# Will this change to a Trainium2 kernel pass its check?

The kernel runs 3 model parts in a row (internvit, dcn, santa) on the 8 cores of one Trainium2 chip. It is written with Tile and Bass and kept as a source tree under src/, which a build step joins into one file. The check builds it, runs it in the instruction-level simulator with the race detector on, and compares the outputs with a reference. The source before the change passes.

## The change

~~~diff
--- a/src/common/flow.py
+++ b/src/common/flow.py
@@ -18,8 +18,8 @@
         self.done, self.lanes, self.section, self.loads = done, lanes, section, {}
         for name, lane in lanes.items():
             setattr(self, name, lane)
-    def load(self, lane, sem, out, in_):
-        lane.eng.dma_start(out=out, in_=in_).then_inc(sem, 16)
+    def load(self, lane, sem, out, in_, **how):
+        lane.eng.dma_start(out=out, in_=in_, **how).then_inc(sem, 16)
         self.loads[sem] = self.loads.get(sem, 0) + 16
         return (sem, self.loads[sem], self.section)
     def finish(self, mark, *tensors):
--- a/src/common/stream.py
+++ b/src/common/stream.py
@@ -16,19 +16,23 @@
             if i == part:
                 return self.slot(key)[:, at : at + a * b].rearrange("p (a b) -> p a b", a=a)
             at += a * b
-    def issue(self, flow, upto, credit=None):
+    def issue(self, flow, upto, credit=None, fine=False):
         flow.sp.wait(credit)
         last = self.keys.index(upto)
         while self.next <= last:
             key = self.keys[self.next]
-            for part, (src, _) in enumerate(self.loads[key]):
-                self.marks[key] = flow.load(flow.sp, self.sems[self.slots[key]], self.view(key, part), src)
+            for part, (src, (a, b)) in enumerate(self.loads[key]):
+                out, sem = self.view(key, part), self.sems[self.slots[key]]
+                if not fine:
+                    self.marks[key] = flow.load(flow.sp, sem, out, src)
+                for i in range(a if fine else 0):
+                    self.marks[key] = flow.load(flow.sp, sem, out[:, i, :], src[:, i, :], max_dma_last_dim=512)
             flow.finish(self.marks[key], self.slot(key))
             self.next += 1
-    def behind_sends(self, flow, upto):
+    def behind_sends(self, flow, upto, **how):
         m = flow.pool.tick(flow.pool.eng.memset(self.beat[:], 0.0))
         flow.finish(m, self.beat)
-        self.issue(flow, upto, m)
+        self.issue(flow, upto, m, **how)
     def ready(self, lane, key):
         lane.wait(self.marks[key])
 
--- a/src/internvit/attend.py
+++ b/src/internvit/attend.py
@@ -22,8 +22,6 @@
         f.dve.wait(m)
         self.free[u] = f.dve.tick(nc.vector.tensor_reduce(v.mneg[:, s % 2, qb, 64:65], buf[:], AX.XY, ALU.max, negate=True))
         self.units += 1
-    def projected(self, f):
-        return (f.pe.sem, f.pe.n, f.pe.section)
     def max_row(self, f, s):
         half, h = STAGES[s]
         v, nc = self.v, self.k.nc
--- a/src/internvit/enter.py
+++ b/src/internvit/enter.py
@@ -6,19 +6,18 @@
 def run(k, v, att):
     pp = k.arena.pp
     with k.flows.section("vit_attention") as f:
-        k.stream.issue(f, "c0")
-        k.spid = k.nc.sync.partition_id()
+        k.stream.issue(f, "down3")
         turn, proj = Turn(k, f, v), Project(k, f, v)
         vbank = [pp[2][:, i, :].rearrange("p (b c) -> p b c", b=4) for i in range(2)]
+        rows_of_bias(k, f, v)
         turn.block(2)
         turn.block(3)
-        rows_of_bias(k, f, v)
         proj.lift()
         xa = [turn.out[i] for i in range(2, 4)]
         k0, q, k1 = pp[1][:, 0, :], pp[1][:, 1, :], pp[3][:, 0, :]
-        proj.heads(1, 0, k0, xa)
         turn.block(4)
         turn.block(5)
+        proj.heads(1, 0, k0, xa)
         proj.heads(0, 0, q, xa)
         turn.block(6)
         turn.block(7)
@@ -33,21 +32,21 @@
         f.pe.wait(proj.spreadable)
         proj.values(0, vbank[0], xa, 0)
         att.max_unit(f, 0, 0, [proj.done[1, 0, 0], proj.done[0, 0, 0], proj.done[1, 1, 0], proj.columns])
+        att.max_unit(f, 0, 1, [turned, proj.copied[1, 1]])
         proj.values(0, vbank[0], xa, 1)
-        att.max_unit(f, 0, 1, [turned, proj.copied[1, 1]])
+        att.max_unit(f, 0, 2)
         proj.values(1, vbank[1], xb, 0)
-        att.max_unit(f, 0, 2)
+        att.max_unit(f, 0, 3)
         proj.values(1, vbank[1], xb, 1)
-        att.max_unit(f, 0, 3)
-        f.pe.wait(proj.done[0, 0, 0], proj.copied[0, 0])
-        proj.heads(0, 1, q, xb)
-        proj.close(0, 1, q)
         att.max_row(f, 0)
         f.pe.wait(proj.done["v", 1], proj.done["v", 0])
-        projected = att.projected(f)
-        att.mixfree = [proj.copied[1, 0], proj.copied[0, 1]]
-        att.ready = {1: [proj.done[1, 0, 1], proj.done[0, 0, 1], proj.done[1, 1, 1]], 2: [proj.done[0, 1, 0]], 3: [proj.done[0, 1, 1]]}
-        att.stage(f, 0, True)
+        att.mixfree = [proj.copied[1, 0], None]
+        att.ready[1] = [proj.done[1, 0, 1], proj.done[0, 0, 1], proj.done[1, 1, 1]]
+        f.pe.wait(proj.done[0, 0, 0], proj.copied[0, 0])
+        half = lambda i: lambda: proj.heads(0, 1, q, xb, range(4 * i, 4 * i + 4))
+        att.stage(f, 0, True, between={5: [half(0)], 6: [half(1), lambda: proj.close(0, 1, q)]})
+        att.mixfree[1] = proj.copied[0, 1]
+        att.ready.update({2: [proj.done[0, 1, 0]], 3: [proj.done[0, 1, 1]]})
         att.stage(f, 1, True, v.mixa)
         att.stage(f, 2, True, v.mixa)
         last = att.read[att.blocks - 1]
@@ -55,8 +54,8 @@
         f.finish(att.exps[att.blocks - 1], pp[2])
         f.finish(att.row[3], v.qa, pp[0], pp[3])
         f.finish(last, pp[1], v.qa, v.ka, v.va, v.pT, k.c.ident)
-        f.finish(projected, v.xnT)
-        f.finish(att.read[0], v.srall, v.lift, k.c.invs, k.c.inv)
+        f.finish(proj.closed[0, 1], v.xnT)
+        f.finish(att.read[8], v.srall, v.lift, k.c.invs, k.c.inv)
         f.finish(proj.done[0, 1, 1], v.rsb, v.raw)
         f.finish(proj.done["v", 1], v.rscol)
         f.finish(proj.const, v.head, v.tail, k.c.rest, k.c.turn)
--- a/src/internvit/half_b.py
+++ b/src/internvit/half_b.py
@@ -16,7 +16,7 @@
 def run(k, v, m, att):
     pp = k.arena.pp
     with k.flows.section("vit_half_b") as f:
-        k.stream.behind_sends(f, "su0")
+        k.stream.behind_sends(f, "c1")
         xt, xb = prepare(k, f, v, m, pp[3][:, 1, :].bitcast(BF16).rearrange("p (k q) -> p k q", k=8))
         a = Half(k, f, v, m, "A", pp[0][:, 1, 0:128], f.dve)
         banks = [pair[:, 0, 0:256].rearrange("p (k q) -> p k q", k=4) for pair in (pp[0], pp[3])]
--- a/src/internvit/ln1.py
+++ b/src/internvit/ln1.py
@@ -14,28 +14,30 @@
     k.nc.scalar.preload_act_table_set(LOG_EXP)
     k.apid = k.nc.scalar.partition_id()
     xl = f.load(f.act, k.sems.own[0], v.xl[:], x[bass.ds(k.apid * P, P), :])
+    issued = f.act.tick(k.nc.scalar.copy(v.mr[:, 2:3], k.c.turn[:]))
+    f.finish(issued, k.c.turn)
     for i, n in enumerate(("g_a", "b_a")):
         f.load(f.act, k.sems.early, v.gb[:, i, :], ins[cfg.N + n].rearrange("(p j) -> p j", p=P))
     for b, n in enumerate("qkv"):
         e = f.load(f.act, k.sems.early, v.brow[0:1, b, :], ins[cfg.N + "b_" + n].rearrange("(o c) -> o c", o=1))
-    issued = f.act.tick(k.nc.scalar.copy(v.mr[:, 2:3], k.c.turn[:]))
-    f.finish(issued, k.c.turn)
     quarter(0)
+    f.sp.wait(issued)
     weights = [f.load(f.sp, k.sems.w[b], v.wraw[:, b], ins[cfg.N + "w_" + n].rearrange("(p j) c -> p j c", p=P)) for b, n in enumerate("qkv")]
     for mark in weights:
         f.finish(mark, v.wraw)
-    f.sp.wait(issued)
     for i in range(1, 4):
         quarter(i)
     f.finish(k.late.load(f, f.sp, k.sems.late), v.pk1)
     return xl, e, weights, issued
 def own_rows(k, v):
-    pairs = k.ins[cfg.N + "x"][0:384, :].rearrange("(n t) c -> t n c", t=2)
     x = k.ins[cfg.N + "x"]
+    pairs = x[0:384, :].rearrange("(n t) c -> t n c", t=2)
+    with k.flows.section("vit_first_loads") as f:
+        k.stream.issue(f, "up0")
     with k.flows.section("vit_own") as f:
-        pid = k.nc.gpsimd.partition_id()
+        k.spid = k.nc.sync.partition_id()
         for at, n, rows in ((0, 24, pairs[1]), (24, 24, pairs[0]), (48, 16, x[384:512, :]), (64, 64, x[512:1024, :])):
-            own = f.load(f.pool, k.sems.own[1], v.xo[at : at + n, :], rows[bass.ds(pid * n, n), :])
+            own = f.load(f.sp, k.sems.own[1], v.xo[at : at + n, :], rows[bass.ds(k.spid * n, n), :])
         f.finish(own, v.xo)
 def padding(k, v):
     with k.flows.section("vit_padding") as f:
@@ -46,12 +48,13 @@
         xl, e, weights, issued = start_loads(k, f, v)
         zeroed = f.dve.tick(nc.vector.memset(v.bsel[:], 0.0))
         f.finish(f.dve.tick(nc.vector.memset(v.lift[:], 0.0)), v.lift)
+        fixed_parts(k, f, v)
         warm(k, pp[1][:, 0, :], 16)
         turn = Turn(k, f, v)
         f.pe.wait(v.loaded[0])
         turn.block(0)
         turn.block(1)
-        warm(k, pp[1][:, 0, :], 24)
+        warm(k, pp[1][:, 0, :], 40)
         f.dve.wait(statistics_of(k, f, v.st6, v.xl, 2, xl))
         m = aggregate(k, f, [v.mr[:, 0:2]], [v.st6[:]])
         f.act.wait(m)
@@ -77,16 +80,15 @@
         f.finish(m, v.sr, v.mr, v.t9, v.lnv, v.xl, v.st6, c.eps6, pp[2])
         f.finish(t, c.ident, c.ones, pp[1])
         scale_weights(f, bsel, *weights)
-        fixed_parts(k, f, v)
         for b, pair in ((0, pp[0]), (1, pp[3])):
             f.finish(turn.out[b], v.xnT, pair)
 def fixed_parts(k, f, v):
-    for part, value, tensors in ((v.va[:, 0, :, 64:128], 1.0, ()), (v.va[:, 1, :, 0:64], 1.0, (v.va,)), (v.mneg[:], 0.0, (v.mneg,))):
+    parts = ((v.va[:, 0, :, 64:128], 1.0, ()), (v.va[:, 1, :, 0:64], 1.0, (v.va,)), (v.mneg[:], 0.0, (v.mneg,)))
+    parts += ((v.ka[64:128, :, :], 1.0, (v.ka,)), (v.qa[64:128, :, :], 0.0, (v.qa,)))
+    for part, value, tensors in parts:
         m = f.pool.tick(k.nc.gpsimd.memset(part, value))
         f.pool.wait(m)
         f.finish(m, *tensors)
-    for t, value in ((v.ka, 1.0), (v.qa, 0.0)):
-        f.finish(f.dve.tick(k.nc.vector.memset(t[64:128, :, :], value)), t)
 class Turn:
     def __init__(self, k, f, v):
         self.k, self.f, self.v = k, f, v
--- a/src/internvit/mlp.py
+++ b/src/internvit/mlp.py
@@ -7,7 +7,7 @@
     nc, pp = k.nc, k.arena.pp
     k.pid = nc.vector.partition_id()
     with k.flows.section("vit_mlp_a") as f:
-        k.stream.behind_sends(f, "sd0")
+        k.stream.behind_sends(f, "su2")
         nc.scalar.preload_act_table_set(GELU)
         b = Half(k, f, v, m, "B", pp[3][:, 1, 0:128], f.dve)
         up = Up(k, f, m, "A")
--- a/src/internvit/qkv.py
+++ b/src/internvit/qkv.py
@@ -23,7 +23,7 @@
         f.finish(m, v.ws, v.wraw, v.gain)
 class Project:
     def __init__(self, k, f, v):
-        self.k, self.f, self.v, self.done, self.copied = k, f, v, {}, {}
+        self.k, self.f, self.v, self.done, self.copied, self.closed = k, f, v, {}, {}, {}
         rows = v.srall[:].rearrange("p r c -> p (r c)")
         self.halves = [rows[:, cfg.HALF * h : cfg.HALF * (h + 1)].rearrange("p (n t) -> p t n", t=2) for h in range(2)]
     def rows(self, half, b):
@@ -59,7 +59,7 @@
         f, v, nc = self.f, self.v, self.k.nc
         s = slice(half * cfg.HALF, (half + 1) * cfg.HALF)
         f.pe.wait(self.const)
-        m = f.pe.tick(nc.tensor.matmul(bank, v.lift[:, P * i : P * (i + 1)], self.halves[half], start=False, stop=True))
+        m = self.closed[i, half] = f.pe.tick(nc.tensor.matmul(bank, v.lift[:, P * i : P * (i + 1)], self.halves[half], start=False, stop=True))
         out, a = (v.qa, v.ka)[i], slice(64, P)
         f.dve.wait(m, self.spreadable)
         self.done[i, half, 0] = f.dve.tick(nc.vector.tensor_mul(out[0:64, 0, s], bank[0:64, :], v.rsb[0:64, half, :]))
--- a/src/santa/mlp.py
+++ b/src/santa/mlp.py
@@ -7,7 +7,7 @@
 def run_up(k, s, b, c):
     pp, nc = k.arena.pp, k.nc
     with k.flows.section("santa_up") as f:
-        k.stream.behind_sends(f, "sd3")
+        k.stream.behind_sends(f, "sd3", fine=True)
         for p in (b, c):
             p.within(f)
         norm = Norm(k, f, s, spread(k, f, s, pp[2], b.evacuate), pp[2])
--- a/src/schedule.py
+++ b/src/schedule.py
@@ -24,8 +24,8 @@
 def internvit(k, line, v, m, d, s, att):
     ln1.statistics(k, v, lambda f, *ready: qkv.scale_weights(k, f, v, *ready))
     line.gather((v.srall[0 : ln1.ROWS], v.sr[0 : ln1.ROWS], "R p c -> S p R c"))
+    ln1.own_rows(k, v)
     enter.run(k, v, att)
-    ln1.own_rows(k, v)
     enter.to_owners(line, v.mixa, v.gotA)
     line.settle()
     half_b.run(k, v, m, att)
~~~

## Review

The change moves weight loads, memsets, own-row loads and attention pieces. How do Flow.load, finish and the lane waits count semaphores and release tiles?

~~~text
$ cat -n src/common/flow.py | sed -n '1,50p'
1	from contextlib import contextmanager
2	ENGINES = ("pe", "act", "dve", "pool", "sp")
3	SETS = 3
4	class Lane:
5	    def __init__(self, eng, sem, section):
6	        self.eng, self.sem, self.section, self.n, self.seen = eng, sem, section, 0, {}
7	    def tick(self, ins):
8	        ins.then_inc(self.sem, 1)
9	        self.n += 1
10	        return (self.sem, self.n, self.section)
11	    def wait(self, *marks):
12	        for mark in marks:
13	            if mark is not None and mark[2] == self.section and self.seen.get(id(mark[0]), 0) < mark[1]:
14	                self.seen[id(mark[0])] = mark[1]
15	                self.eng.wait_ge(mark[0], mark[1])
16	class Flow:
17	    def __init__(self, done, lanes, section):
18	        self.done, self.lanes, self.section, self.loads = done, lanes, section, {}
19	        for name, lane in lanes.items():
20	            setattr(self, name, lane)
21	    def load(self, lane, sem, out, in_):
22	        lane.eng.dma_start(out=out, in_=in_).then_inc(sem, 16)
23	        self.loads[sem] = self.loads.get(sem, 0) + 16
24	        return (sem, self.loads[sem], self.section)
25	    def finish(self, mark, *tensors):
26	        self.done.setdefault(mark[:2], []).extend(t[:] for t in tensors)
27	    def end(self, *tensors, lanes=ENGINES):
28	        for name in lanes:
29	            if self.lanes[name].n:
30	                self.finish((self.lanes[name].sem, self.lanes[name].n), *tensors)
31	class Flows:
32	    def __init__(self, tc):
33	        nc = tc.nc
34	        self.tc, self.count = tc, 0
35	        self.engines = dict(pe=nc.tensor, act=nc.scalar, dve=nc.vector, pool=nc.gpsimd, sp=nc.sync)
36	        shared = dict(pool=tc.alloc_semaphore("pool"), sp=None)
37	        self.sems = [shared | {e: tc.alloc_semaphore(f"{e}{i}") for e in ENGINES[:3]} for i in range(SETS)]
38	    @contextmanager
39	    def section(self, name):
40	        sems = self.sems[self.count % SETS]
41	        self.count += 1
42	        done = {}
43	        flow = Flow(done, {e: Lane(self.engines[e], sems[e], self.count) for e in ENGINES}, self.count)
44	        with self.tc.tile_critical(name=name, done=done):
45	            yield flow
46	            for lane in flow.lanes.values():
47	                if lane.n:
48	                    done.setdefault((lane.sem, lane.n), [])
49	            for sem, n in flow.loads.items():
50	                done.setdefault((sem, n), [])
~~~

Stream.issue records one mark per key, and Lane.wait skips marks of other sections, so section counts matter; Flows.section rotates three semaphore sets with pool shared. In what order does src/schedule.py run the sections that the change reorders?

~~~text
$ cat -n src/schedule.py | sed -n '1,80p'
1	import concourse.bass as bass
2	from src.common import consts
3	from src.common.types import P
4	from src.dcn import cross0, cross1, finish, weights
5	from src.internvit import enter, half_b, ln1, qkv
6	from src.internvit import mlp as vmlp
7	from src.internvit.attend import Attend
8	from src.outputs import store
9	from src.santa import config as santa
10	from src.santa import mlp as smlp
11	from src.santa.down import reduce
12	from src.setup import arrivals, setup
13	SEMS = 30
14	def run(k):
15	    v, m, d, s = setup(k)
16	    pp, tiles = k.arena.pp, arrivals(v, m, d, s)
17	    att = Attend(k, v, (pp[0], pp[3]), [pp[2][:, i, :] for i in range(2)], [pp[1][:, i, :] for i in range(2)])
18	    ln1.padding(k, v)
19	    consts.make(k)
20	    with k.x.line(SEMS, [t[:] for t in tiles]) as line:
21	        internvit(k, line, v, m, d, s, att)
22	        dcn(k, line, m, d, s)
23	        tokens(k, line, m, d, s)
24	def internvit(k, line, v, m, d, s, att):
25	    ln1.statistics(k, v, lambda f, *ready: qkv.scale_weights(k, f, v, *ready))
26	    line.gather((v.srall[0 : ln1.ROWS], v.sr[0 : ln1.ROWS], "R p c -> S p R c"))
27	    enter.run(k, v, att)
28	    ln1.own_rows(k, v)
29	    enter.to_owners(line, v.mixa, v.gotA)
30	    line.settle()
31	    half_b.run(k, v, m, att)
32	    line.to_sibling(m.hA[:, 1], m.hA[:, 0])
33	    enter.to_owners(line, v.mixb, v.gotB)
34	    line.settle()
35	    vmlp.first(k, v, m, lambda f: weights.fold(k, f), lambda f: small_loads(k, f, d, s))
36	    line.to_sibling(m.hB[:, 1], m.hB[:, 0])
37	    line.settle()
38	    line.to_sibling(m.gA[:], m.sA[:])
39	    vmlp.second_up(k, m)
40	    vmlp.total_a(k, m)
41	    first, *rest = [(p.yT, getattr(m, "y0A" + p.name), "R p j q -> S p R j q") for p in d.parts]
42	    line.gather(first)
43	    line.gather(*rest)
44	def dcn(k, line, m, d, s):
45	    a, b, c = d.parts
46	    x1 = lambda p: line.gather((p.x1all, p.x1h, "R p m c -> S p R m c"))
47	    d2 = lambda p: (p.d2got, p.d2p, "R p s c -> s p R c")
48	    st = lambda p: (p.stall[0 : p.rows], p.st[0 : p.rows], "R p b c -> S p R b c")
49	    h2 = lambda p: (p.h2all, p.h2, "R p c -> S p R c")
50	    cross0.run(k, d, m)
51	    x1(a), line.swap(d2(a)), x1(c)
52	    cross1.run_a(k, d, m)
53	    line.gather(h2(a)), line.gather(st(a)), x1(b)
54	    finish.run_a(k, d, m, s)
55	    line.gather((s.st3all[0 : a.rows], d.st3[0 : a.rows], "R p b c -> S p R b c"))
56	    for i in range(2):
57	        line.gather((s.yall[:, i], d.y1T[:, i], "R p t -> S p R t"))
58	    tokens_sent = line.keep_count()
59	    line.swap(d2(b), d2(c))
60	    others = cross1.others(k, d, m, s)
61	    line.to_sibling(m.gB[:], m.sB[:])
62	    line.settle(tokens_sent)
63	    vmlp.total_b(k, m)
64	    smlp.run_up(k, s, *others)
65	    line.gather(*(tile(p) for tile in (st, h2) for p in (b, c)))
66	def small_loads(k, f, d, s):
67	    b_down = k.ins[santa.N + "b_down"]
68	    weights.load_columns(k, f, d)
69	    own = [(s.bd[:, P * i : P * i + P], b_down[bass.ds(k.spid * P + 1024 * i, P)]) for i in range(2)]
70	    f.finish(weights.load_rows(k, f, d, *own), s.bd)
71	def rows(s, p):
72	    every = s.every1[p.name]
73	    return lambda r: every[0 : p.rows, r], p.y1[0 : p.rows], every
74	def own_rows(s, m, half):
75	    every = s.every0[half]
76	    return lambda r: every[:, r], getattr(m, "y0r" + half)[:], every
77	def tokens(k, line, m, d, s):
78	    a, b, c = d.parts
79	    line.to_first(own_rows(s, m, "A"))
80	    smlp.own_rows(k, s, m)
~~~

The attention pieces now receive a between argument. How does src/internvit/attend.py use mixfree and read?

~~~text
$ cat -n src/internvit/attend.py | sed -n '1,80p'
1	from src.internvit import config as cfg
2	from src.common.types import ACT, ALU, AX, P
3	STAGES = [(0, 0), (0, 1), (1, 0), (1, 1)]
4	RING = 4
5	UNITS_AT = (0, 1, 3, 4)
6	class Attend:
7	    def __init__(self, k, v, maxbufs, scorebanks, mixbanks):
8	        self.k, self.v, self.maxbufs, self.scorebanks, self.mixbanks = k, v, maxbufs, scorebanks, mixbanks
9	        self.units, self.free = 0, [None, None]
10	        self.exps, self.summed = {}, {}
11	        self.blocks, self.read = 0, {}
12	        self.row, self.mixfree, self.ready = {}, [None, None], {}
13	    def max_unit(self, f, s, qb, after=()):
14	        half, h = STAGES[s]
15	        v, nc = self.v, self.k.nc
16	        u = self.units % 2
17	        buf, q = self.maxbufs[u], half * cfg.HALF + qb * P
18	        f.pe.wait(self.free[u], *after)
19	        for j in range(2):
20	            ins = nc.tensor.matmul(buf[:, j, :], v.qa[:, h, q : q + P], v.ka[:, h, 512 * j : 512 * j + 512], start=True, stop=True)
21	        m = f.pe.tick(ins)
22	        f.dve.wait(m)
23	        self.free[u] = f.dve.tick(nc.vector.tensor_reduce(v.mneg[:, s % 2, qb, 64:65], buf[:], AX.XY, ALU.max, negate=True))
24	        self.units += 1
25	    def projected(self, f):
26	        return (f.pe.sem, f.pe.n, f.pe.section)
27	    def max_row(self, f, s):
28	        half, h = STAGES[s]
29	        v, nc = self.v, self.k.nc
30	        u = self.units % 2
31	        buf = self.maxbufs[u][:, 0, :]
32	        f.pe.wait(self.free[u], self.free[1 - u])
33	        for qb in range(4):
34	            ins = nc.tensor.matmul(buf[0:72, qb * P : (qb + 1) * P], v.mneg[:, s % 2, qb, :], self.k.c.ident[:], start=True, stop=True)
35	        m = self.rowed = f.pe.tick(ins)
36	        f.dve.wait(m)
37	        self.free[u] = self.row[s] = f.dve.tick(nc.vector.tensor_copy(v.qa[64:65, h, half * cfg.HALF : (half + 1) * cfg.HALF], buf[64:65, 0:512]))
38	        self.units += 1
39	    def score(self, f, s, kb):
40	        half, h = STAGES[s]
41	        v, nc = self.v, self.k.nc
42	        n = self.blocks
43	        f.pe.wait(self.row[s], self.exps.get(n - 2))
44	        bank = self.scorebanks[n % 2]
45	        m = f.pe.tick(nc.tensor.matmul(bank, v.ka[:, h, kb * P : (kb + 1) * P], v.qa[:, h, half * cfg.HALF : (half + 1) * cfg.HALF], start=True, stop=True))
46	        f.act.wait(m, self.read.get(n - RING))
47	        self.exps[n] = f.act.tick(nc.scalar.activation(v.pT[:, n % RING, :], bank, ACT.Exp, scale=cfg.SCALE))
48	        self.blocks += 1
49	    def mix(self, f, s, kb):
50	        h = STAGES[s][1]
51	        v, nc = self.v, self.k.nc
52	        n = self.blocks - 1 - (self.last - kb)
53	        f.pe.wait(self.exps[n], self.mixfree[s % 2] if kb == 0 else None)
54	        self.read[n] = f.pe.tick(nc.tensor.matmul(self.mixbanks[s % 2], v.va[:, h, kb, :], v.pT[:, n % RING, :], start=kb == 0, stop=kb == 7))
55	    def invert(self, f, s, step):
56	        h = STAGES[s][1]
57	        v, nc = self.v, self.k.nc
58	        a, z = slice(64 * h, 64 * h + 64), slice(64 - 64 * h, P - 64 * h)
59	        rc = v.rc[a, :]
60	        if step == 0:
61	            f.act.wait(self.summed[s])
62	            self.log = f.act.tick(nc.scalar.activation(rc, self.mixbanks[s % 2][z, :], ACT.Ln))
63	        else:
64	            f.act.wait(self.log)
65	            self.inverse = f.act.tick(nc.scalar.activation(rc, rc, ACT.Exp, scale=-1.0))
66	    def divide(self, f, s, out):
67	        h = STAGES[s][1]
68	        v, nc = self.v, self.k.nc
69	        a = slice(64 * h, 64 * h + 64)
70	        f.dve.wait(self.inverse, self.summed[s])
71	        halves = lambda ap: ap.rearrange("p (t n) -> p t n", t=2)
72	        mix, rc = halves(self.mixbanks[s % 2][a, :]), halves(v.rc[a, :])
73	        if STAGES[s][0]:
74	            pieces = [(out[a, :].rearrange("p (n t) -> p t n", t=2), lambda ap: ap)]
75	        else:
76	            cores = out[a, :].rearrange("p (s q) -> p s q", s=8)
77	            by_core = lambda t: lambda ap: ap[:, t, 0:192].rearrange("p (s q) -> p s q", s=8)
78	            rest = lambda ap: ap[:, :, 192:256].rearrange("p t (s q) -> p s q t", s=8)
79	            pieces = [(cores[:, :, 0:24], by_core(1)), (cores[:, :, 24:48], by_core(0))]
80	            pieces.append((cores[:, :, 48:64].rearrange("p s (q t) -> p s q t", t=2), rest))
~~~

Project is used by the attention section through heads, lift, close and values. Which banks, engines and marks do these use in src/internvit/qkv.py, and what does heads accept as its last argument?

~~~text
$ cat -n src/internvit/qkv.py | sed -n '1,80p'
1	from src.internvit import config as cfg
2	from src.internvit.ln1 import ROWS
3	from src.common.pe import accumulate
4	from src.common.types import ACT, ALU, P
5	def lift_rows(k):
6	    return k.arena.pp[2][0:ROWS, 1, 0:384]
7	def rows_of_bias(k, f, v):
8	    nc, c, out = k.nc, k.c, lift_rows(k)
9	    for j in range(cfg.KB):
10	        nc.tensor.matmul(out, v.bsel[:, j, :], v.wraw[:, :, j, :], start=j == 0, stop=False)
11	    m = f.pe.tick(nc.tensor.matmul(out, c.pos[0:1, :], v.brow[0:1, :, :], start=False, stop=False))
12	    f.finish(m, v.wraw, v.bsel, v.brow, c.pos)
13	def scale_weights(k, f, v, bsel, *weights):
14	    nc = k.nc
15	    f.act.wait(bsel, *weights)
16	    f.dve.wait(bsel, *weights)
17	    for j in range(cfg.KB):
18	        if j < 2:
19	            a = nc.scalar.activation(v.ws[:, :, j, :], v.wraw[:, :, j, :], ACT.Identity, scale=v.gain[:, j : j + 1])
20	        else:
21	            d = nc.vector.tensor_scalar(v.ws[:, :, j, :], v.wraw[:, :, j, :], v.gain[:, j : j + 1], None, ALU.mult)
22	    for m in (f.act.tick(a), f.dve.tick(d)):
23	        f.finish(m, v.ws, v.wraw, v.gain)
24	class Project:
25	    def __init__(self, k, f, v):
26	        self.k, self.f, self.v, self.done, self.copied = k, f, v, {}, {}
27	        rows = v.srall[:].rearrange("p r c -> p (r c)")
28	        self.halves = [rows[:, cfg.HALF * h : cfg.HALF * (h + 1)].rearrange("p (n t) -> p t n", t=2) for h in range(2)]
29	    def rows(self, half, b):
30	        return self.halves[half][:, b // 2, P * (b % 2) : P * (b % 2) + P]
31	    def lift(self):
32	        f, v, nc, c, out = self.f, self.v, self.k.nc, self.k.c, lift_rows(self.k)
33	        for j in range(cfg.KB):
34	            ins = nc.tensor.matmul(out, c.neg[:], v.ws[:, :, j, :], start=False, stop=j == cfg.KB - 1)
35	        m = f.pe.tick(ins)
36	        f.dve.wait(m)
37	        nc.vector.tensor_copy(v.head[0:ROWS, :], out)
38	        m = f.dve.tick(nc.vector.tensor_scalar(v.tail[0:ROWS, :], out, c.rest[0:ROWS, :], None, ALU.mult))
39	        f.dve.wait(m)
40	        self.const = f.dve.tick(nc.vector.scalar_tensor_tensor(v.lift[0:ROWS, :], v.head[0:ROWS, :], c.turn[0:ROWS, :], v.tail[0:ROWS, :], ALU.mult, ALU.add))
41	    def inverses(self, banks, columns):
42	        f, v, nc, c = self.f, self.v, self.k.nc, self.k.c
43	        for half in range(2):
44	            m = f.pe.tick(nc.tensor.matmul(banks[half], c.invs[:], self.halves[half], start=True, stop=True))
45	            f.act.wait(m)
46	            self.spreadable = f.act.tick(nc.scalar.copy(v.rsb[:, half, :], banks[half]))
47	        for b in range(8):
48	            ins = nc.tensor.matmul(columns[:, b : b + 1], self.rows(b // 4, b % 4), c.inv[:], start=True, stop=True)
49	        m = f.pe.tick(ins)
50	        f.dve.wait(m)
51	        self.columns = f.dve.tick(nc.vector.tensor_copy(v.rscol[:], columns[:, 0:8]))
52	    def heads(self, i, half, bank, xt, blocks=range(cfg.KB)):
53	        f, v, nc = self.f, self.v, self.k.nc
54	        s = slice(half * cfg.HALF, (half + 1) * cfg.HALF)
55	        f.pe.wait(*xt)
56	        for j in blocks:
57	            nc.tensor.matmul(bank, v.ws[:, i, j, :], v.xnT[:, j, s], start=j == 0, stop=False)
58	    def close(self, i, half, bank):
59	        f, v, nc = self.f, self.v, self.k.nc
60	        s = slice(half * cfg.HALF, (half + 1) * cfg.HALF)
61	        f.pe.wait(self.const)
62	        m = f.pe.tick(nc.tensor.matmul(bank, v.lift[:, P * i : P * (i + 1)], self.halves[half], start=False, stop=True))
63	        out, a = (v.qa, v.ka)[i], slice(64, P)
64	        f.dve.wait(m, self.spreadable)
65	        self.done[i, half, 0] = f.dve.tick(nc.vector.tensor_mul(out[0:64, 0, s], bank[0:64, :], v.rsb[0:64, half, :]))
66	        f.act.wait(m)
67	        raw = v.raw[a, 2 * half + i, :]
68	        self.copied[i, half] = f.act.tick(nc.scalar.copy(raw, bank[a, :]))
69	        f.pool.wait(self.copied[i, half], self.spreadable)
70	        self.done[i, half, 1] = f.pool.tick(nc.gpsimd.tensor_tensor(out[0:64, 1, s], raw, v.rsb[a, half, :], ALU.mult))
71	    def values(self, half, bank, xt, part):
72	        f, v, nc = self.f, self.v, self.k.nc
73	        f.pe.wait(*xt, self.const)
74	        for b in (2 * part, 2 * part + 1):
75	            p = half * 4 + b
76	            terms = [(v.xnT[:, j, p * P : (p + 1) * P], v.ws[:, 2, j, :]) for j in range(cfg.KB)]
77	            ins = accumulate(self.k, bank[:, b, :], terms + [(self.rows(half, b), v.lift[:, 2 * P :])])
78	        m = f.pe.tick(ins)
79	        if part:
80	            f.act.wait(m, self.columns)
~~~

Closing bank q inside stage 0 must precede mix into the same bank. How do the stage lines place between, max units and rows?

~~~text
$ cat -n src/internvit/attend.py | sed -n '80,103p'
80	            pieces.append((cores[:, :, 48:64].rearrange("p s (q t) -> p s q t", t=2), rest))
81	        for to, part in pieces:
82	            ins = nc.vector.tensor_mul(to, part(mix), part(rc))
83	        self.mixfree[s % 2] = f.dve.tick(ins)
84	    def stage(self, f, s, ahead, before=None, between=None, late=0):
85	        if before is not None:
86	            self.invert(f, s - 1, 0)
87	        for kb in range(cfg.KB):
88	            self.last = kb
89	            self.score(f, s, kb)
90	            if before is not None and kb == 0:
91	                self.invert(f, s - 1, 1)
92	            if ahead and kb in UNITS_AT:
93	                self.max_unit(f, s + 1, UNITS_AT.index(kb), self.ready.get(s + 1, ()))
94	            if before is not None and kb == late:
95	                self.divide(f, s - 1, before)
96	            for work in (between or {}).get(kb, ()):
97	                work()
98	            if kb == cfg.KB - 1 and ahead:
99	                self.max_row(f, s + 1)
100	            if kb:
101	                self.mix(f, s, kb - 1)
102	        self.mix(f, s, cfg.KB - 1)
103	        self.summed[s] = self.read[self.blocks - 1]
~~~

Stream slots and key order decide what the changed issue points c0 to down3, up0, su0 to c1 and sd0 to su2 overwrite. Which lines of src/setup.py plan the stream?

~~~text
$ cat -n src/setup.py | sed -n '1,34p'
1	from types import SimpleNamespace
2	from src.common.params import Pack
3	from src.dcn import config as dcn
4	from src.dcn import plan as dplan
5	from src.dcn.parts import PARTS, Part
6	from src.internvit import config as vit
7	from src.internvit import plan as vplan
8	from src.santa import config as santa
9	from src.santa import plan as splan
10	SLOTS = [*range(19), 0, 12, 9]
11	def setup(k):
12	    sem, ins = k.tc.alloc_semaphore, k.ins
13	    some = lambda name, n: [sem(f"{name}{i}") for i in range(n)]
14	    k.sems = SimpleNamespace(x=some("x", 4), own=some("own", 2), w=some("w", 3), early=sem("early"), late=sem("late"), tail=sem("tail"), rows=sem("rows"))
15	    k.stream.plan(vit.loads(ins) + dcn.loads(ins) + santa.loads(ins), SLOTS)
16	    place, over = k.arena.place, k.arena.over_slots
17	    v, m, d, s = place("vit", vplan.ENTER), place("mlp", vplan.MLP), place("dcn", dplan.PLACES), place("santa", splan.PLACES)
18	    more = [(d, place("dcn2", dplan.LATER)), (d, over("dcn3", dplan.OVER_UP, 2, 4)), (d, over("dcn4", dplan.OVER_C0, 10)), (d, over("dcn5", dplan.OVER_H2, 2, 4)), (d, over("dcn6", dplan.OVER_WO, 1))]
19	    more += [(s, place("santa2", splan.OVER_Y)), (s, over("santa3", splan.OVER_UP, 2, 4))]
20	    more += [(s, over(f"santa_{n}", places, n)) for n, places in splan.OVER_SLOTS.items()]
21	    for layer, tensors in more:
22	        vars(layer).update(vars(tensors))
23	    for n in ("y2a", "y2b", "every2a", "every2b"):
24	        setattr(s, n, [getattr(s, n + i) for i in "01"])
25	    d.parts = [Part(d, *p) for p in PARTS]
26	    s.every0, s.every1 = ({p: getattr(s, n + p) for p in parts} for n, parts in (("every0", "AB"), ("every1", "ABC")))
27	    k.stream.beat = v.beat
28	    v.xs = [getattr(v, f"xs{i}") for i in range(4)]
29	    k.late = Pack(k, vit.LATE, v.pk1, v.cols1, v.cols1b)
30	    k.tail = Pack(k, dcn.COLUMNS + santa.COLUMNS, d.pk2, d.cols2)
31	    return v, m, d, s
32	def arrivals(v, m, d, s):
33	    parts = [getattr(p, n) for n in ("yT", "x1all", "d2got", "stall", "h2all") for p in d.parts]
34	    return [v.srall, v.gotA, v.gotB, *(getattr(m, n + h) for n in "hg" for h in "AB"), *parts, s.st3all, s.yall, *s.every0.values(), *s.every1.values(), s.got0, s.got1, *s.every2a, *s.every2b]
~~~

SLOTS gives 0 to 18 and then 0, 12 and 9. Does src/santa/mlp.py wait for su3 and sd0 in the section that now issues them?

~~~text
$ cat -n src/santa/mlp.py | sed -n '1,50p'
1	import concourse.bass as bass
2	from src.dcn.rows import turn_own
3	from src.common.pe import turn
4	from src.common.types import BF16, P
5	from src.santa.down import down
6	from src.santa.up import Norm, spread, up
7	def run_up(k, s, b, c):
8	    pp, nc = k.arena.pp, k.nc
9	    with k.flows.section("santa_up") as f:
10	        k.stream.behind_sends(f, "sd3")
11	        for p in (b, c):
12	            p.within(f)
13	        norm = Norm(k, f, s, spread(k, f, s, pp[2], b.evacuate), pp[2])
14	        banks = [pp[i // 2][:, i % 2, :].rearrange("p (m q) -> p m q", m=2) for i in range(4)]
15	        between = {2: [b.turn], 3: [c.statistics, b.statistics], 5: [c.keep, b.keep]}
16	        between[10] = [lambda: b.total(b.kept), lambda: c.total(c.kept), b.hidden, c.hidden]
17	        hid, done = up(k, f, s, norm, banks, between)
18	        blocks = s.yall[:].rearrange("p m r t -> p (m r) t")
19	        for i in range(2):
20	            m = f.dve.tick(nc.vector.tensor_copy(s.res[:, i : i + 1, :], blocks[:, bass.ds((k.pid % 2) * 8 + k.pid // 2 + 4 * i, 1), :]))
21	        f.finish(m, s.res, s.yall)
22	        f.finish(norm.last, pp[2], s.mv, s.st3all)
23	        f.finish(norm.h[15], s.tt, s.rs, k.c.eps5)
24	        f.finish(hid, pp[0], pp[1], s.hid, k.tail.cols)
25	        f.finish(c.summed, pp[3])
26	        f.finish(done, s.h, *(k.stream.slot(f"su{j}") for j in range(4)))
27	        f.end(k.c.identf, k.c.ident, lanes=("pe",))
28	def own_rows(k, s, vm):
29	    with k.flows.section("vit_rows") as f:
30	        f.finish(turn_own(k, f, vm.y0B, vm.y0rB, s.every0["B"], k.arena.pp[2][:, 0, :]), k.arena.pp[2])
31	def run_down(k, s, i):
32	    pp = k.arena.pp
33	    with k.flows.section(f"santa_down{i}") as f:
34	        z, out = down(k, f, s, i, [pp[j // 2][:, j % 2, :] for j in range(4)])
35	        for m in out:
36	            f.finish(m, pp[0], pp[1])
37	        f.finish(z, s.hid, *(k.stream.slot(f"sd{j}") for j in range(4)))
38	def token_rows(k, s):
39	    pp, nc = k.arena.pp, k.nc
40	    with k.flows.section("santa_tokens") as f:
41	        for n in range(4):
42	            b, g = n // 2, n % 2
43	            bank = pp[n // 2][:, n % 2, :].bitcast(BF16)[0:96, :]
44	            blocks = [s.yall[:, j % 2, j // 2, 96 * b : 96 * b + 96] for j in range(8 * g, 8 * g + 8)]
45	            t = f.pe.tick(turn(k, [bank[:, P * i : P * i + P] for i in range(8)], blocks))
46	            lane, copy = ((f.dve, nc.vector.tensor_copy), (f.act, nc.scalar.copy))[n % 2]
47	            lane.wait(t)
48	            m = lane.tick(copy(s.every1["A"][0:96, b, 1024 * g : 1024 * g + 1024], bank))
49	            f.finish(m, s.every1["A"], pp[0], pp[1])
50	        f.finish(t, s.yall, k.c.ident)
~~~

The setup lines showed the slot list but not the keys beside it. Do the readers of the su weights in src/santa/up.py wait on the stream mark in their own section?

~~~text
$ cat -n src/santa/up.py | sed -n '1,52p'
1	from src.santa import config as cfg
2	from src.common.norm import aggregate, inverse_root
3	from src.common.types import ACT, ALU, GELU, P
4	def spread(k, f, s, bank, beside):
5	    nc, c = k.nc, k.c
6	    m = aggregate(k, f, [s.mv[0:96, b, :] for b in range(2)], [s.st3all[0:96, :, b, :] for b in range(2)])
7	    r = inverse_root(k, f, s.rs[0:96], s.mv[0:96, :, 1], c.eps5[0:96], m)
8	    nc.scalar.preload_act_table_set(GELU)
9	    beside()
10	    f.pe.wait(m, r)
11	    for i in range(2):
12	        for b in range(2):
13	            col = s.mv[0:96, b, 0:1] if i == 0 else s.rs[0:96, b : b + 1]
14	            ins = nc.tensor.matmul(bank[:, i, 96 * b : 96 * b + 96], col.broadcast_to([96, P]), c.identf[0:96, 0:96], start=b == 0, stop=b == 1, skip_group_check=True)
15	    return f.pe.tick(ins)
16	class Norm:
17	    def __init__(self, k, f, s, spread, rows):
18	        self.k, self.f, self.s, self.spread, self.rows, self.h = k, f, s, spread, rows, []
19	    def block(self, j):
20	        k, f, s, nc, n = self.k, self.f, self.s, self.k.nc, len(self.h)
21	        t = s.tt[:, n % 4, :]
22	        f.dve.wait(self.spread, self.h[n - 4] if n > 3 else None)
23	        m = f.dve.tick(nc.vector.tensor_tensor(t, s.yall[:, j % 2, j // 2, :], self.rows[:, 0, 0:192], ALU.subtract))
24	        f.dve.wait(m)
25	        m = self.last = f.dve.tick(nc.vector.tensor_tensor(t, t, self.rows[:, 1, 0:192], ALU.mult))
26	        f.act.wait(m)
27	        self.h.append(f.act.tick(nc.scalar.activation(s.h[:, j, :], t, ACT.Identity, bias=k.tail.col(cfg.N + "b_m", j), scale=k.tail.col(cfg.N + "g_m", j))))
28	def up(k, f, s, norm, banks, between):
29	    nc = k.nc
30	    w = [k.stream.view(f"su{j}") for j in range(4)]
31	    order = [*range(0, 16, 2), *range(1, 16, 2)]
32	    def mul(m, j):
33	        return nc.tensor.matmul(banks[m // 2][:, m % 2, 0:192], w[j // 4][:, j % 4, m * P : (m + 1) * P], s.h[:, j, :], start=j == order[0] and m % 2 == 0, stop=j == order[-1], skip_group_check=True)
34	    for n, j in enumerate(order[:12]):
35	        norm.block(j)
36	        for work in between.get(n, ()):
37	            work()
38	        f.pe.wait(norm.h[n])
39	        for m in range(8):
40	            mul(m, j)
41	    for j in order[12:]:
42	        norm.block(j)
43	    for bank in range(4):
44	        for m in (2 * bank, 2 * bank + 1):
45	            for n, j in enumerate(order[12:], 12):
46	                f.pe.wait(norm.h[n])
47	                ins = mul(m, j)
48	        done = f.pe.tick(ins)
49	        f.act.wait(done)
50	        for m in (2 * bank, 2 * bank + 1):
51	            out = f.act.tick(nc.scalar.activation(s.hid[:, m, :], banks[bank][:, m % 2, 0:192], ACT.Gelu_apprx_tanh, bias=k.tail.col(cfg.N + "b_up", m)))
52	    return out, done
~~~

The setup lines concatenated vit, dcn and santa loads without printing names and shapes. Which keys and shapes does src/santa/config.py define, and in what order?

~~~text
$ grep -rnE . src/santa/config.py
1:N = "santa_"
2:EPS = 1e-5
3:T = 192
4:COLUMNS = [N + n for n in ("g_m", "b_m", "b_up")]
5:def loads(ins):
6:    rows = lambda n: ins[N + n].rearrange("(k p) c -> p k c", p=128)
7:    out = [(f"su{j}", [(rows("w_up")[:, 4 * j : 4 * j + 4, :], (4, 1024))]) for j in range(4)]
8:    return out + [(f"sd{j}", [(rows("w_down")[:, 2 * j : 2 * j + 2, :], (2, 2048))]) for j in range(4)]
~~~

The santa lines showed run_up reading view su3 at up.py lines 30 to 33 with waits on norm.h, and config.py ordering su0 to su3 before sd0 to sd3. Which calls over the whole of src/ issue stream keys or wait for their marks?

~~~text
$ grep -rnE 'behind_sends|\.issue\(|\.ready\(|\.marks|slot_|\.sems\[|stream\.next' src
src/internvit/mlp.py:10:        k.stream.behind_sends(f, "sd0")
src/internvit/half_b.py:19:        k.stream.behind_sends(f, "su0")
src/internvit/enter.py:9:        k.stream.issue(f, "c0")
src/dcn/weights.py:7:        k.stream.ready(f.dve, key)
src/common/flow.py:40:        sems = self.sems[self.count % SETS]
src/common/stream.py:4:        self.sems = [tc.alloc_semaphore(f"slot_{i}") for i in range(len(arena.ring))]
src/common/stream.py:5:        self.keys, self.loads, self.slots, self.marks = [], {}, {}, {}
src/common/stream.py:25:                self.marks[key] = flow.load(flow.sp, self.sems[self.slots[key]], self.view(key, part), src)
src/common/stream.py:26:            flow.finish(self.marks[key], self.slot(key))
src/common/stream.py:28:    def behind_sends(self, flow, upto):
src/common/stream.py:31:        self.issue(flow, upto, m)
src/common/stream.py:33:        lane.wait(self.marks[key])
src/common/exchange.py:15:        return self.cc.sems[self.used - 1]
src/santa/mlp.py:10:        k.stream.behind_sends(f, "sd3")
~~~

The hazards are bank q reuse in stage 0, semaphore set reuse from the extra section, su3 and sd0 loaded within santa_up, and fine DMA counts. The lines so far did not show how a critical section waits for tiles or clears semaphores. Where do the docs speak of done marks and a critical section?

~~~text
$ grep -rnE 'done=|tile_critical' docs
(library or docs, not printed)
~~~

ready is called in src/dcn/weights.py line 7 alone. The docs search pointed to 02-tile.md lines 118 to 160. What does Tile order inside and between sections with done?

~~~text
$ cat -n docs/trainium-docs/programming-models/02-tile.md | sed -n '116,168p'
(library or docs, not printed)
~~~

The lines show su3 issued inside santa_up and read there by PE without a wait on its mark. Does the check report a data race?

## Verdict

1. The change moves stream issues: down3 in vit_attention, c1 in vit_half_b, su2 in vit_mlp_a. santa_up now issues su3 and sd0 besides sd1 to sd3.
2. Before, vit_mlp_a issued up to sd0, so su3 was loaded in an earlier section, and Tile made santa_up's reads wait for its slot mark (02-tile.md line 153).
3. Now load and reader share one section. up.py lines 30 to 33 read view su3 on PE, waiting on norm.h alone; ready is called in dcn/weights.py line 7 alone. Between the instructions of one body Tile adds no waits (line 118). The DMA write and the PE read of su3's slot are unordered: this likely fires.
4. sd0 is read in santa_down, another section, so its mark orders it.
5. Bank q: the close at kb 6 precedes max_row at kb 7 (attend.py lines 96 to 99); DVE order and the wait on row in score cover its DVE reader before stage 1 mixes, and mixfree[1] covers ACT.
6. vit_first_loads and vit_own, now both ahead of vit_attention, make it share ln1.statistics' semaphores; Tile holds increments for the earlier count (line 157).
7. Still open: increments under max_dma_last_dim, and xo's early load. Both weigh less. A bad read is possible if PE comes first, but a data race is likely reported.

Forecast: data race.

## The check

~~~text
tile_stack_internvit_dcn_santa.py: 37 modules, 1722 lines
E   concourse.bass_interp.WorkerRaceCondition: Worker process crashed during simulation: 1 (exit code 1), 2 (exit code 1), 3 (exit code 1), 4 (exit code 1), 5 (exit code 1), 6 (exit code 1), 7 (exit code 1), 8 (exit code 1)
E   Worker 1 raised bass_rust.RaceCondition: Single-core race (core 0)
E   READ(timed_kernel/ring17_111) without proper synchronization with prior op WRITE(timed_kernel/ring17_111) that updates slot_17 to 16, but this READ only waited on slot_17 >= 0. The prior op is SDMA packets on HWDGE queue of SP (qSPDynamicHW) engines 0,1,2,3,4,5,6,7,8,9,10,11,12,13,14,15 (#48 on engine 0).
E   Prior Instruction I-3459 :  SP DMACopy wait:S[x2]>=16 out=[dt.bfloat16@timed_kernel/ring17_111_set:[[4096, 128], [256, 4], [1, 256]]] in=[dt.bfloat16@santa_w_up_set+1572864:[[1024, 128], [256, 4], [1, 256]]] queue=qSPDynamicHW mode=Copy oob_is_err=True cce_op=AluOpType.bypass single_packet=False ant_dge_precooked=True  update:S[slot_17]+=16 layer=timed_kernel
E   Current Instruction I-3594 :  PE Matmult wait:S[act0]>=29 out=[dt.float32@pp0_set:[[1024, 128], [1, 192]]] in=[dt.bfloat16@timed_kernel/santa_8_h_260_set+2304:[[3072, 128], [1, 192]], dt.bfloat16@timed_kernel/ring17_111_set:[[4096, 128], [1, 128]]] start_tensor_calc=False stop_tensor_calc=False tile_size=(128, 128) tile_position=(0, 0)  layer=timed_kernel
E   Prior WRITE AP: PhysicalAccessPattern(ap=[[4096, 128], [256, 4], [1, 256]], offset=0, dtype=dt.bfloat16, dynamic_ap_info=None, memref='timed_kernel/ring17_111', memsetref='timed_kernel/ring17_111_set', shape_register=None, bass_ap=None)
E   Current READ AP: PhysicalAccessPattern(ap=[[4096, 128], [1, 128]], offset=0, dtype=dt.bfloat16, dynamic_ap_info=None, memref='timed_kernel/ring17_111', memsetref='timed_kernel/ring17_111_set', shape_register=None, bass_ap=None)
E   Shadow view of prior WRITE:1542
E   Shadow view of current READ:1655
E   Prior Instruction Traceback:
E     File "test_sim_stack_internvit_dcn_santa.py", line 1161, in test_tile_stack_internvit_dcn_santa
E       _rtest()
E     File "test_sim_stack_internvit_dcn_santa.py", line 867, in test_tile_stack_internvit_dcn_santa
E       _ret = tile_stack_internvit_dcn_santa_kernel(tc, ins, outs)
E     File "src/main.py:23, in tile_stack_internvit_dcn_santa_kernel
E       schedule__run(k)
E     File "src/schedule.py:22, in schedule__run
E       schedule__dcn(k, line, m, d, s)
E     File "src/schedule.py:64, in schedule__dcn
E       santa_mlp__run_up(k, s, *others)
E     File "src/santa/mlp.py:10, in santa_mlp__run_up
E       k.stream.behind_sends(f, "sd3", fine=True)
E     File "src/common/stream.py:35, in behind_sends
E       self.issue(flow, upto, m, **how)
E     File "src/common/stream.py:29, in issue
E       self.marks[key] = flow.load(flow.sp, sem, out[:, i, :], src[:, i, :], max_dma_last_dim=512)
E     File "src/common/flow.py:22, in load
E       lane.eng.dma_start(out=out, in_=in_, **how).then_inc(sem, 16)
E   Current Instruction Traceback:
E     File "test_sim_stack_internvit_dcn_santa.py", line 1161, in test_tile_stack_internvit_dcn_santa
E       _rtest()
E     File "test_sim_stack_internvit_dcn_santa.py", line 867, in test_tile_stack_internvit_dcn_santa
E       _ret = tile_stack_internvit_dcn_santa_kernel(tc, ins, outs)
E     File "src/main.py:23, in tile_stack_internvit_dcn_santa_kernel
E       schedule__run(k)
E     File "src/schedule.py:22, in schedule__run
E       schedule__dcn(k, line, m, d, s)
E     File "src/schedule.py:64, in schedule__dcn
E       santa_mlp__run_up(k, s, *others)
E     File "src/santa/mlp.py:17, in santa_mlp__run_up
...
E     File "src/santa/up.py:33, in mul
E       return nc.tensor.matmul(banks[m // 2][:, m % 2, 0:192], w[j // 4][:, j % 4, m * common_types__P : (m + 1) * common_types__P], s.h[:, j, :], start=j == order[0] and m % 2 == 0, stop=j == order[-1], skip_group_check=True)
E   caused by RuntimeError: in instruction I-3594: OpDebugInfo(OpDebugInfoData { op_name: None, tensorizer_id: None, filename: Some("tile_stack_internvit_dcn_santa.py"), lineno: Some(1528), bass_funcname: Some("santa_up__up.<locals>.mul"), kernel_name: Some("test_tile_stack_internvit_dcn_santa:timed_kernel"), 
E   (The other workers' errors are in this exception's `raised`, and on stderr.)
1 failed
~~~

## Finding the cause

The check answered yes: a RaceCondition on ring17 between an SP load that updates slot_17 to 16 and a PE matmul at up.py line 33 that waited for slot_17 at 0. Does a wait on the mark of su3 ahead of its products, with the later issue kept, let the kernel pass?

The message names an SP DMA writing ring17 from santa_w_up (I-3459, slot_17 += 16) and a PE matmul reading ring17 (I-3594) that waited on act0 alone. The change lowers the key issued by vit_mlp_a from sd0 to su2 (src/internvit/mlp.py line 10), so su3, slot 17, is loaded by behind_sends in santa_up (src/santa/mlp.py line 10). The products of up in src/santa/up.py run in that same section and wait for norm.h only. With done=, Tile makes a body's instructions wait for earlier work on their tensors, but between the instructions of one body it adds no waits, so the wait it formerly gave has gone. With fine, su3 takes four loads of 16, since its shape is (4, 1024), and its last mark is slot_17 at 64. PE needs that wait before j = 12, the first block of su3.

~~~diff
--- a/src/santa/up.py
+++ b/src/santa/up.py
@@ -36,6 +36,7 @@
         for work in between.get(n, ()):
             work()
         f.pe.wait(norm.h[n])
+        k.stream.ready(f.pe, f"su{j // 4}")
         for m in range(8):
             mul(m, j)
     for j in order[12:]:
~~~

The check likely passes. The marks of su0 to su2 belong to earlier sections, so Lane.wait skips them; for su3, PE waits for slot_17 at 64 before j = 12, and the later blocks 13 and 15 follow on PE in order. The load of su3 does not wait for these products, so no deadlock is likely.

~~~text
tile_stack_internvit_dcn_santa.py: 37 modules, 1723 lines
Relative error of output 0 in the simulator: 2.665e-03
Relative error of output 1 in the simulator: 4.486e-03
Relative error of output 2 in the simulator: 5.110e-03
1 passed
~~~

## Why

The change ends the issue in vit_mlp_a (src/internvit/mlp.py) at su2 instead of sd0, so behind_sends in santa_up (src/santa/mlp.py) now loads su3 into ring17 on SP's queue. The products in src/santa/up.py, in the same section, waited on norm.h but not on the mark of su3. The failing run reported a RaceCondition: a PE matmul read ring17 having waited only for slot_17 >= 0, after an SP DMA that raises slot_17 to 16. The patch added only stream.ready on PE in the first loop of products, left the new issue points in place, and the check passed. Here the kernel passed without a PE wait on su3's mark in up when su3 was loaded in an earlier section than its products; with su3 loaded in santa_up itself, it failed without that wait and passed with it.

Read before the verdict: src/common/flow.py:1-50, src/schedule.py:1-80, src/internvit/attend.py:1-80, src/internvit/qkv.py:1-80, src/internvit/attend.py:80-103, src/setup.py:1-34, src/santa/mlp.py:1-50, src/santa/up.py:1-52, docs/trainium-docs/programming-models/02-tile.md:116-168.
